# Will this change to a Trainium2 kernel pass its check?

The kernel runs 3 model parts in a row (sdxl, openelm, qwen317) on the 8 cores of one Trainium2 chip. It is written with Tile and Bass and kept as a source tree under src/, which a build step joins into one file. The check builds it, runs it in the instruction-level simulator with the race detector on, and compares the outputs with a reference. The source before the change passes.

## The change

~~~diff
--- a/src/openelm/plan.py
+++ b/src/openelm/plan.py
@@ -13,7 +13,7 @@
     ("e_wo", 53248, [128, 6, 1536], BF16, "s_ag", "e_attn"),
     ("e_wg", 71680, [128, 12, 448], BF16, "s_rs", "e_ffn"),
     ("e_wu", 82432, [128, 12, 448], BF16, "s_rs", "e_ffn"),
-    ("e_wdn", 93184, [128, 4, 1536], BF16, "e_ag", "e_ffn"),
+    ("e_wdn", 93184, [128, 4, 1536], BF16, "e_kv", "e_ffn"),
     ("e_tab", 207360, [96, 4, 5, 32], F32, "s_ffn", "e_in"),
     ("e_mask", 209920, [128, 256], BF16, "s_ffn", "e_attn"),
     ("permE", 210432, [128, 128], BF16, "setup", "q_in"),
--- a/src/qwen317/plan.py
+++ b/src/qwen317/plan.py
@@ -5,9 +5,9 @@
     "q_sum": [("sums", (2, 3), ()), ("spare", (4,), ())],
 }
 REGIONS = [
-    ("q_wg", 0, [128, 16, 768], BF16, "e_kv", "q_ffn"),
+    ("q_wg", 0, [128, 16, 768], BF16, "s_rs", "q_ffn"),
     ("q_wu", 24576, [128, 16, 768], BF16, "e_ag", "q_ffn"),
-    ("q_wdn", 105472, [128, 6, 2048], BF16, "e_rs", "q_ffn"),
+    ("q_wdn", 105472, [128, 6, 2048], BF16, "e_ag", "q_ffn"),
     ("pickQ", 211136, [128, 64], F32, "s_ffn", "q_sum"),
     ("q_hR", 147456, [128, 8, 192], BF16, "q_ag", "q_ffn"),
     ("q_rsR", 156672, [64, 8, 512], BF16, "q_rs", "q_sum"),
--- a/src/schedule.py
+++ b/src/schedule.py
@@ -25,7 +25,7 @@
         setup.load(k)
         attn.run(k)
         attn.exchange(k)
-        stream.go("wco1", "gate", "up", sent=["opS0", "opS1", "ckvS"])
+        stream.go("wco1", "gate", "up", sent=["opS0", "opS1a", "opS1b", "ckvS"])
         rows.run(k)
         ffn.gather(k)
         setup.burst(k, "small_tables", k.pool, tables.small_loads(k))
@@ -33,16 +33,15 @@
         ffn.run(k)
         ffn.exchange(k)
         hand_over.finish(k)
-        stream.go("e_up", sent=["rsS0", "rsS1", "rsS2", "rsS3a", "rsS3b"])
+        stream.go("e_up", "q_gate0", sent=["rsS0", "rsS1", "rsS2", "rsS3a", "rsS3b"])
         with e_qkv.exchange(k):
             hand_over.run(k)
-        stream.go("q_gate0", "q_gate1", sent=["e_kvS"])
+        stream.go("q_gate1", "e_down", sent=["e_kvS"])
         e_attn.run(k)
         e_ffn.gather(k)
-        stream.go("e_down", "q_up0", "q_up1", sent=["e_hS"])
+        stream.go("q_up0", "q_up1", "q_down0", sent=["e_hS"])
         with e_ffn.exchange(k):
             e_ffn.run(k)
-        stream.go("q_down0", sent=["e_rsS0", "e_rsS1a", "e_rsS1b"])
         q_intake.run(k)
         q_ffn.gather(k)
         q_intake.own_out(k)
--- a/src/sdxl/attn.py
+++ b/src/sdxl/attn.py
@@ -6,6 +6,8 @@
 from src.common.warm import warm
 from src.sdxl import cross_kv
 from src.sdxl.config import SLOTS
+CHUNKS = ((("opS0", 0, 0, 512), ("opS0", 512, 512, 512), ("opS0", 1024, 1024, 256)),
+          (("opS1a", 0, 0, 512), ("opS1a", 512, 512, 128), ("opS1b", 0, 640, 512), ("opS1b", 512, 1152, 128)))
 class Heads:
     def __init__(self, s):
         self.s = s
@@ -65,19 +67,18 @@
         self.mixed = s.pe.did(inst)
         order = lambda ap, axes: ap.rearrange(f"p ({axes}) -> p r m t", r=8, m=2)
         self.mixes[i] = s.act.take(s.pe, self.mixed, order(t["mixS"][0:m, i, :], "m r t"), order(mp[0:m, :], "r m t"))
-    def project(self, m, slots):
-        s, t, used = self.s, self.s.k.t, {}
-        for n, ps in enumerate(t.banks("attn", f"out{m}")):
-            a, width = 512 * n, min(512, 1280 - 512 * n)
+    def project(self, m, slots, only=range(4)):
+        s, t = self.s, self.s.k.t
+        for n, (ps, (name, at, a, width)) in enumerate(zip(t.banks("attn", f"out{m}"), CHUNKS[m])):
+            if n not in only:
+                continue
             for i in slots:
                 s.pe.wait(s.act, self.mixes[i])
                 rows = SLOTS[i]
                 inst = s.pe.eng.matmul(ps[:, 0:width], t["mixS"][0:rows, i, 128 * m:128 * m + 128], t["s_wo"][0:rows, i, a:a + width], start=i == 0, stop=i == 2)
             if slots[-1] == 2:
                 lane = (s.dve, s.act)[(n + m) % 2]
-                used[lane.name] = lane, lane.take(s.pe, s.pe.did(inst), t[f"opS{m}"][:, a:a + width], ps[:, 0:width])
-        for lane, n in used.values():
-            s.ready(lane, n, t[f"opS{m}"])
+                s.ready(lane, lane.take(s.pe, s.pe.did(inst), t[name][:, at:at + width], ps[:, 0:width]), t[name])
 def run(k):
     with section(k, "attn") as s:
         for lane in (s.act, s.dve):
@@ -92,19 +93,21 @@
             heads.scores(u)
             if u < 4:
                 warm(s, 1 + u % 2, "attn")
-            source.go((0, 0, 0, 0, 3, 3, 2, 3, 3, 2)[u])
+            source.go((0, 0, 0, 3, 3, 3, 2, 3, 2, 0)[u])
+            if u > 7:
+                heads.project(0, (0,), (u - 8,))
             heads.normalize(u - 1)
             heads.turn(u - 2)
             if u == 6:
                 heads.mix(0)
         heads.normalize(9)
         put = source.take()
-        warm(s, 3, "attn")
+        warm(s, 3, "attn", "idle")
         heads.turn(8)
         heads.mix(1)
         heads.turn(9)
         s.pe.wait(s.act, max(put, heads.exp[9]))
-        heads.project(0, (0,))
+        heads.project(0, (0,), (2,))
         heads.mix(2)
         heads.project(0, (1,))
         heads.project(0, (2,))
@@ -116,5 +119,5 @@
         s.finished(s.dve, "P", "PT", "st2", *k.pair)
 def exchange(k):
     t = k.t
-    send_groups(k, [(sums_to_owners(t["opR"], [(m, 0, t[f"opS{m}"]) for m in range(2)], 2), [t["opR"][:]]), cross_kv.sends(k)])
+    send_groups(k, [(sums_to_owners(t["opR"], [(0, 0, t["opS0"]), (1, 0, t["opS1a"]), (1, 640, t["opS1b"])], 2), [t["opR"][:]]), cross_kv.sends(k)])
 
--- a/src/sdxl/ffn.py
+++ b/src/sdxl/ffn.py
@@ -37,7 +37,7 @@
     t = k.t
     with section(k, "sdxl_ffn") as s:
         s.act.eng.preload_act_table(Act.Gelu_apprx_tanh)
-        warm(s, 18, "ffn")
+        warm(s, 22, "ffn")
         clear(s, t["y0R"])
         make_orders(s)
         tables.make(s)
--- a/src/sdxl/plan.py
+++ b/src/sdxl/plan.py
@@ -2,8 +2,8 @@
 BANKS = {
     "ln1": [("turned", (0, 1, 2), ()), ("vectors", (7,), ()), ("spare", (6,), ())],
     "qkv": [("spare", (6,), ()), ("k", (4, 5), ()), ("v", (7, 0), ()), ("q", (1, 2), ()), ("last", (3,), ()), ("mem", (4, 5), ("k",))],
-    "attn": [("scores", (0, 1), ()), ("turned", (2, 3), ()), ("mixed", (4, 5, 4), ()), ("spare", (7,), ()), ("product", (6,), ()),
-             ("out0", (0, 1, 7), ("scores", "spare")), ("out1", (3, 5, 6), ("turned", "mixed", "product")), ("idle", (2,), ("turned",))],
+    "attn": [("scores", (0, 1), ()), ("turned", (2, 3), ()), ("mixed", (4, 4, 4), ()), ("spare", (7,), ()), ("product", (6,), ()),
+             ("out0", (5, 7, 6), ("product", "spare")), ("out1", (0, 1, 3, 2), ("scores", "turned")), ("idle", (4,), ("mixed",))],
     "rows": [("sums", (0, 1), ()), ("spread", (2, 3, 4, 5), ()), ("vectors", (7,), ()), ("small", (2,), ("spread",)),
              ("turned", (3, 2), ("spread", "small")), ("spare", (6,), ())],
     "cross": [("keys_turned", (7, 6), ()), ("queries", (4, 5, 7), ("keys_turned",)), ("scores", (0, 1, 2), ()),
@@ -17,7 +17,8 @@
     ("s_wv", 12800, [128, 10, 320], BF16, "setup", "s_self"),
     ("s_wckv", 19200, [128, 2, 16, 160], BF16, "setup", "s_self"),
     ("s_wo", 29440, [128, 3, 1280], BF16, "setup", "s_self"),
-    *((f"opS{m}", 47360 + 2560 * m, [128, 1280], BF16, "s_self", "s_mix") for m in range(2)),
+    ("opS0", 47360, [128, 1280], BF16, "s_self", "s_mix"),
+    *((f"opS1{c}", 49920 + 1280 * i, [128, 640], BF16, "s_self", "s_mix") for i, c in enumerate("ab")),
     ("s_wcq", 60160, [128, 10, 1280], BF16, "setup", "s_cq"),
     ("s_wco", 85760, [128, 10, 1280], BF16, "setup", "s_rows"),
     ("s_wg", 0, [128, 10, 640], BF16, "s_mix", "s_ffn"),
~~~

## Review

The change alters the first step of three weight regions in two plan files, reassigns PSUM banks and splits opS1 in a third, and issues three stream pieces in earlier calls of stream.go. How does schedule.py order the phases and the stream pieces before the change?

~~~text
$ cat -n src/schedule.py | sed -n '1,55p'
1	from src.common import consts, setup
2	from src.common.order import section
3	from src.common.stream import Stream
4	from src.openelm import attn as e_attn, ffn as e_ffn, hand_over, loads as e_loads, plan as e_plan, qkv as e_qkv, tables
5	from src.qwen317 import ffn as q_ffn, intake as q_intake, loads as q_loads, plan as q_plan
6	from src.sdxl import attn, ffn, loads as s_loads, plan as s_plan, qkv, rows
7	STEPS = ["setup", "s_self", "s_ckv", "s_mix", "s_oproj", "s_cq", "s_rows", "s_ag", "s_ffn", "s_rs", "e_in", "e_kv", "e_attn", "e_ag", "e_ffn", "e_rs",
8	         "q_in", "q_ag", "q_ffn", "q_rs", "q_sum", "end"]
9	def plan(k):
10	    for table in (consts.REGIONS, s_plan.REGIONS, e_plan.REGIONS, q_plan.REGIONS):
11	        k.t.place_all(table)
12	    for table in (s_plan.BANKS, e_plan.BANKS, q_plan.BANKS):
13	        k.t.plan_banks(table)
14	    return Stream(k, s_loads.loads(k) | e_loads.loads(k) | q_loads.loads(k))
15	def run(k):
16	    stream = plan(k)
17	    with k.tc.manual_schedule():
18	        stream.go("x", "qkv")
19	        stream.go("ckv", "wo", "wcq0", "wcq1", "wco0")
20	        setup.load_first(k)
21	        with section(k, "constants") as s:
22	            consts.make(s)
23	        qkv.run(k)
24	        qkv.exchange(k)
25	        setup.load(k)
26	        attn.run(k)
27	        attn.exchange(k)
28	        stream.go("wco1", "gate", "up", sent=["opS0", "opS1", "ckvS"])
29	        rows.run(k)
30	        ffn.gather(k)
31	        setup.burst(k, "small_tables", k.pool, tables.small_loads(k))
32	        stream.go("down", "e_qkv", "e_wo", sent=["h3S"])
33	        ffn.run(k)
34	        ffn.exchange(k)
35	        hand_over.finish(k)
36	        stream.go("e_up", sent=["rsS0", "rsS1", "rsS2", "rsS3a", "rsS3b"])
37	        with e_qkv.exchange(k):
38	            hand_over.run(k)
39	        stream.go("q_gate0", "q_gate1", sent=["e_kvS"])
40	        e_attn.run(k)
41	        e_ffn.gather(k)
42	        stream.go("e_down", "q_up0", "q_up1", sent=["e_hS"])
43	        with e_ffn.exchange(k):
44	            e_ffn.run(k)
45	        stream.go("q_down0", sent=["e_rsS0", "e_rsS1a", "e_rsS1b"])
46	        q_intake.run(k)
47	        q_ffn.gather(k)
48	        q_intake.own_out(k)
49	        q_intake.send_out(k)
50	        stream.go("q_down1", sent=["q_hS"])
51	        hand_over.store_out(k)
52	        q_intake.store_out(k)
53	        q_ffn.run(k)
54	        q_ffn.exchange(k)
55	        q_ffn.finish(k)
~~~

The schedule shows section(k, name) around engine work, imported from src/common/order.py. How do did, wait, take, ready and finished work there?

~~~text
$ cat -n src/common/order.py | sed -n '1,56p'
1	from contextlib import contextmanager
2	from concourse import mybir
3	class Lane:
4	    def __init__(self, name, eng, sem):
5	        self.name, self.eng, self.sem = name, eng, sem
6	        self.start()
7	    def start(self):
8	        self.n, self.seen = 0, {}
9	    def did(self, inst):
10	        inst.then_inc(self.sem, 1)
11	        self.n += 1
12	        return self.n
13	    def wait(self, lane, n=None):
14	        n = lane.n if n is None else n
15	        if self.seen.get(lane.name, 0) < n:
16	            self.eng.wait_ge(lane.sem, n)
17	            self.seen[lane.name] = n
18	    def copy(self, out, src, scale=None):
19	        if self.name == "act":
20	            return self.did(self.eng.copy(out, src) if scale is None else self.eng.activation(out, src, mybir.ActivationFunctionType.Copy, scale=scale))
21	        if scale is None:
22	            return self.did(self.eng.tensor_copy(out, src))
23	        return self.did(self.eng.tensor_scalar(out=out, in0=src, scalar1=scale, scalar2=None, op0=mybir.AluOpType.mult))
24	    def take(self, pe, n, out, src, scale=None):
25	        self.wait(pe, n)
26	        return self.copy(out, src, scale)
27	class Section:
28	    def __init__(self, k, done):
29	        self.k, self.done, self.last, self.sealed = k, done, [], []
30	        self.pe, self.act, self.dve, self.pool = (k.lanes[n] for n in ("pe", "act", "dve", "pool"))
31	        for lane in k.lanes.values():
32	            lane.start()
33	    def ready(self, lane, n, *tensors):
34	        self.done.setdefault((lane.sem, n), []).extend(t[:] for t in tensors)
35	    def finished(self, lane, *tensors):
36	        self.last.append((lane, [self.k.t[t] if isinstance(t, str) else t for t in tensors]))
37	    def early(self, lane, reads=(), writes=()):
38	        for nop, tensors in ((lane.eng.keepalive_nop, reads), (lane.eng.clobber_nop, writes)):
39	            if tensors:
40	                nop([lane.eng.lower_ap((self.k.t[t] if isinstance(t, str) else t)[:]) for t in tensors])
41	    def seal(self, *lanes):
42	        self.sealed += lanes
43	    def close(self):
44	        for lane in self.sealed:
45	            mark = self.k.t["seal_" + lane.name]
46	            lane.did(lane.eng.copy(mark[:], self.k.t["epsc"][0:1, 0:1]) if lane.name == "act" else lane.eng.memset(mark[:], 0.0))
47	            self.finished(lane, mark)
48	        for lane, tensors in self.last:
49	            self.ready(lane, lane.n, *tensors)
50	@contextmanager
51	def section(k, name):
52	    done = {}
53	    with k.tc.tile_critical(name=name, done=done):
54	        s = Section(k, done)
55	        yield s
56	        s.close()
~~~

The change reworks the project step of src/sdxl/attn.py and the attn bank plan in src/sdxl/plan.py. How does the section before the change order the matrix products, the banks and the evacuations?

~~~text
$ cat -n src/sdxl/attn.py | sed -n '1,80p'
1	from src.common.arena import BF16
2	from src.common.consts import make_pairs
3	from src.common.exchange import send_groups, sums_to_owners
4	from src.common.order import section
5	from src.common.softmax import divide, exponentials, minus_max
6	from src.common.warm import warm
7	from src.sdxl import cross_kv
8	from src.sdxl.config import SLOTS
9	class Heads:
10	    def __init__(self, s):
11	        self.s = s
12	        self.exp, self.norm, self.turned, self.put, self.mixes = {}, {}, {}, {}, {}
13	    def cols(self, u):
14	        st = self.s.k.t["st2"]
15	        return st[:, 3 * u:3 * u + 1], st[:, 3 * u + 1:3 * u + 2], st[:, 3 * u + 2:3 * u + 3]
16	    def scores(self, u):
17	        s, t = self.s, self.s.k.t
18	        hd, j = u // 2, u % 2
19	        i, rows, cols = hd // 2, slice(64 * (hd % 2), 64 * (hd % 2) + 64), slice(128 * j, 128 * j + 128)
20	        q, *keys = (t[x][:] for x in ("qT2", "kTo2", "kTr2")) if hd == 4 else (t[x][rows, i, :] for x in ("qT", "kTo", "kTr"))
21	        ps, (nmax, tot, _) = t.bank("attn", "scores", u % 2), self.cols(u)
22	        if u > 1:
23	            s.pe.wait(s.act, self.exp[u - 2])
24	        for half in range(2):
25	            inst = s.pe.eng.matmul(ps[:, 256 * half:256 * half + 256], q[:, cols], keys[half], start=True, stop=True)
26	        n = minus_max(s, s.pe.did(inst), ps, nmax)
27	        if u >= 4:
28	            s.act.wait(s.pe, self.turned[u - 4])
29	        self.exp[u] = exponentials(s, n, [ps], [t["P"][:, u % 4, :]], nmax, tot)
30	    def normalize(self, u):
31	        _, tot, inv = self.cols(u)
32	        self.norm[u] = divide(self.s, self.exp[u], [self.s.k.t["P"][:, u % 4, :]], tot, inv)
33	    def turn(self, u):
34	        s, t, hd, j = self.s, self.s.k.t, u // 2, u % 2
35	        pt = t.bank("attn", "turned", hd % 2).bitcast(BF16).rearrange("p (k n) -> p k n", k=4)
36	        s.pe.wait(s.dve, self.norm[u])
37	        if hd >= 2:
38	            s.pe.wait(*self.put[hd - 2])
39	        for kt in range(4):
40	            inst = s.pe.eng.transpose(pt[:, kt, 128 * j:128 * j + 128], t["P"][:, u % 4, 128 * kt:128 * kt + 128], t["ident"][:, :])
41	        self.turned[u] = s.pe.did(inst)
42	        if hd == 4:
43	            lane, cols = (s.act, s.dve)[j], slice(128 * j, 128 * j + 128)
44	            n = lane.take(s.pe, self.turned[u], t["PT"][:, 2, :, cols], pt[:, :, cols])
45	            if j:
46	                self.put[hd] = lane, n
47	            else:
48	                s.pe.wait(lane, n)
49	        elif j:
50	            lane = s.dve if hd % 2 else s.act
51	            if hd >= 2:
52	                lane.wait(s.pe, self.mixed)
53	            self.put[hd] = lane, lane.take(s.pe, self.turned[u], t["PT"][:, hd % 2], pt)
54	    def mix(self, i):
55	        s, t, m = self.s, self.s.k.t, SLOTS[i]
56	        heads = range(2 * i, 2 * i + m // 64)
57	        for hd in heads:
58	            s.pe.wait(*self.put[hd])
59	        mp = t.bank("attn", "mixed", i)[:, 0:256]
60	        for kt in range(4):
61	            v = (t["vo"], t["vr"])[kt // 2][:, kt % 2, :]
62	            for hd in heads:
63	                p = 64 * (hd % 2)
64	                inst = s.pe.eng.matmul(mp[p:p + 64, :], v[:, 64 * hd:64 * hd + 64], t["PT"][:, (0, 1, 0, 1, 2)[hd], kt, :], start=kt == 0, stop=kt == 3)
65	        self.mixed = s.pe.did(inst)
66	        order = lambda ap, axes: ap.rearrange(f"p ({axes}) -> p r m t", r=8, m=2)
67	        self.mixes[i] = s.act.take(s.pe, self.mixed, order(t["mixS"][0:m, i, :], "m r t"), order(mp[0:m, :], "r m t"))
68	    def project(self, m, slots):
69	        s, t, used = self.s, self.s.k.t, {}
70	        for n, ps in enumerate(t.banks("attn", f"out{m}")):
71	            a, width = 512 * n, min(512, 1280 - 512 * n)
72	            for i in slots:
73	                s.pe.wait(s.act, self.mixes[i])
74	                rows = SLOTS[i]
75	                inst = s.pe.eng.matmul(ps[:, 0:width], t["mixS"][0:rows, i, 128 * m:128 * m + 128], t["s_wo"][0:rows, i, a:a + width], start=i == 0, stop=i == 2)
76	            if slots[-1] == 2:
77	                lane = (s.dve, s.act)[(n + m) % 2]
78	                used[lane.name] = lane, lane.take(s.pe, s.pe.did(inst), t[f"opS{m}"][:, a:a + width], ps[:, 0:width])
79	        for lane, n in used.values():
80	            s.ready(lane, n, t[f"opS{m}"])
~~~

attn.py lines 68 to 80 showed the old projection; the lines from 81 on were not shown. How do lines 81 to 119 order the loop, the put wait and the closing of the section?

~~~text
$ cat -n src/sdxl/attn.py | sed -n '81,119p'
81	def run(k):
82	    with section(k, "attn") as s:
83	        for lane in (s.act, s.dve):
84	            s.early(lane, reads=(k.pair[0],), writes=("st2", "P"))
85	        make_pairs(s)
86	        heads, source = Heads(s), cross_kv.Products(s)
87	        heads.scores(0)
88	        heads.scores(1)
89	        warm(s, 8, "attn")
90	        heads.normalize(0)
91	        for u in range(2, 10):
92	            heads.scores(u)
93	            if u < 4:
94	                warm(s, 1 + u % 2, "attn")
95	            source.go((0, 0, 0, 0, 3, 3, 2, 3, 3, 2)[u])
96	            heads.normalize(u - 1)
97	            heads.turn(u - 2)
98	            if u == 6:
99	                heads.mix(0)
100	        heads.normalize(9)
101	        put = source.take()
102	        warm(s, 3, "attn")
103	        heads.turn(8)
104	        heads.mix(1)
105	        heads.turn(9)
106	        s.pe.wait(s.act, max(put, heads.exp[9]))
107	        heads.project(0, (0,))
108	        heads.mix(2)
109	        heads.project(0, (1,))
110	        heads.project(0, (2,))
111	        heads.project(1, (0, 1, 2))
112	        warm(s, 4, "attn", "idle")
113	        s.finished(s.pe, "qT", "kTo", "kTr", "qT2", "kTo2", "kTr2", "vo", "vr", "P", "PT", "ident", "mixS", "s_wo", "memT", "s_wckv")
114	        s.seal(s.act, s.dve)
115	        s.finished(s.act, "P", "PT", "mixS", "st2", "epsc", *k.pair)
116	        s.finished(s.dve, "P", "PT", "st2", *k.pair)
117	def exchange(k):
118	    t = k.t
119	    send_groups(k, [(sums_to_owners(t["opR"], [(m, 0, t[f"opS{m}"]) for m in range(2)], 2), [t["opR"][:]]), cross_kv.sends(k)])
~~~

The change alters the argument list of source.go, which the attention loop takes from src/sdxl/cross_kv.py. Which banks and waits does cross_kv use for each counted step, and what does take return?

~~~text
$ cat -n src/sdxl/cross_kv.py | sed -n '1,29p'
1	from src.common.arena import BF16
2	from src.sdxl.config import CKV, KT_MEM
3	RUN = 4
4	def turn(s, half):
5	    t, n = s.k.t, KT_MEM // 2
6	    ps = t.bank("qkv", "mem", half).bitcast(BF16).rearrange("p (k n) -> p k n", k=n)
7	    for i in range(n):
8	        g, j = divmod(n * half + i, RUN)
9	        first = 128 * RUN * g + j
10	        inst = s.pe.eng.transpose(ps[:, i, :], t["mem"][:, first:128 * RUN * (g + 1):RUN], t["ident"][:, :])
11	    s.act.take(s.pe, s.pe.did(inst), t["memT"][:, n * half:n * half + n, :], ps)
12	class Products:
13	    def __init__(self, s):
14	        self.s, self.i = s, 0
15	        self.ps = s.k.t.bank("attn", "product")[:, 0:2 * CKV]
16	    def go(self, n):
17	        s, t = self.s, self.s.k.t
18	        for kk in range(self.i, min(self.i + n, KT_MEM)):
19	            inst = s.pe.eng.matmul(self.ps.rearrange("p (a n) -> p a n", a=2), t["memT"][:, kk, :], t["s_wckv"][:, :, kk, :], start=kk == 0, stop=kk == KT_MEM - 1)
20	            if kk == KT_MEM - 1:
21	                self.made = s.pe.did(inst)
22	        self.i += n
23	    def take(self):
24	        n = self.s.act.take(self.s.pe, self.made, self.s.k.t["ckvS"][:, :], self.ps)
25	        self.s.ready(self.s.act, n, self.s.k.t["ckvS"])
26	        return n
27	def sends(k):
28	    t = k.t
29	    return [(t[dst][:], t["ckvS"][:, CKV * i:CKV * i + CKV], "repeat", "R p f -> S p R f", {}) for i, dst in enumerate(("ckR", "cvR"))], [t["ckR"][:], t["cvR"][:]]
~~~

Lines 101 to 106 make the PE wait for max(put, exp[9]), and cross_kv.py lines 23 to 26 return the activation lane's count of the ckvS copy. Hazard A: with mixed on (4, 4, 4), mix(2) may overwrite bank 4 before the ACT copy counted by mixes[1] has read it. Hazard B concerns banks 5, 7, 6 and 0 to 3 of out0 and out1. What waits do the softmax helpers add?

~~~text
$ cat -n src/common/softmax.py | sed -n '1,16p'
1	from src.common.kernel import Act, Alu, AX
2	def minus_max(s, n, ps, out):
3	    s.dve.wait(s.pe, n)
4	    return s.dve.did(s.dve.eng.tensor_reduce(out=out, in_=ps, axis=AX.X, op=Alu.max, negate=True))
5	def exponentials(s, n, ps, P, nmax, tot):
6	    s.act.wait(s.dve, n)
7	    for b, (src, out) in enumerate(zip(ps, P)):
8	        n = s.act.did(s.act.eng.activation(out, src, Act.Exp, bias=nmax[:, b:b + 1], accum_out=tot[:, b:b + 1]))
9	    return n
10	def divide(s, n, P, tot, inv):
11	    dve = s.dve
12	    dve.wait(s.act, n)
13	    dve.wait(dve, dve.did(dve.eng.reciprocal(inv, tot)))
14	    for b, out in enumerate(P):
15	        n = dve.did(dve.eng.tensor_scalar(out=out, in0=out, scalar1=inv[:, b:b + 1], scalar2=None, op0=Alu.mult))
16	    return n
~~~

Softmax lines 1 to 16 add DVE waits on the PE, on ACT and on the DVE itself, and an ACT wait on the DVE. For hazard B, which bank and operands does warm use, and does it wait on any lane?

~~~text
$ cat -n src/common/warm.py | sed -n '1,6p'
1	def warm(s, n, stage, use="spare"):
2	    ident = s.k.t["ident"]
3	    moving = ident[:, :].unsqueeze(1).broadcast_to([128, 4, 128])
4	    bank = s.k.t.bank(stage, use)
5	    for _ in range(n):
6	        s.pe.eng.matmul(bank, ident[:, :], moving, start=True, stop=True)
~~~

warm.py line 6 writes its bank from the PE with no wait of warm's own. Hazard A needs the rule by which the check judges a PSUM bank that one engine reads while another rewrites it. Which pages in docs speak of the race detector and of happens-before order?

~~~text
$ grep -rnE 'race.?detect|happens.before|vector.clock|data race|detect_race' docs
(library or docs, not printed)
~~~

The grep in docs pointed to memories/02-psum.md lines 189 and 206 for bank conflicts. Does that page call two accesses a conflict by missing order, and for which partitions?

~~~text
$ cat -n docs/trainium-docs/memories/02-psum.md | sed -n '178,225p'
(library or docs, not printed)
~~~

The PSUM page states that unordered accesses by two engines to one bank and 32-partition quadrant are reported. Which lines of the Tile page state the rules for done and what Tile leaves unordered inside a tile_critical?

~~~text
$ grep -rnE 'done=|inside (a|the) .*critical|hand-written wait' docs/trainium-docs/programming-models/02-tile.md
(library or docs, not printed)
~~~

The Tile page said at line 118 that Tile adds no waits between the instructions of a tile_critical body. Hazard A rests on whether an unordered pair is reported by missing order or only on coincidence in time. Where does lib/concourse name PsumBankConflict?

~~~text
$ grep -rnE PsumBankConflict lib/concourse
(library or docs, not printed)
~~~

The grep pointed to race_detector.pyi line 44. Does that stub define the conflict by missing order or by coincidence in time?

~~~text
$ cat -n lib/concourse/race_detector.pyi | sed -n '1,75p'
(library or docs, not printed)
~~~

The stub at lines 44 to 49 gives two cases: accesses by two engines to one PSUM bank and 32-partition quadrant that no order separates, or writes to it by two Tensor Engine matmuls of different row tiles. The first is a matter of missing order. Worked through on attn.py lines 101 to 109, mix(2) rewrites bank 4 with no PE wait for mixes[1]. Hazard A stands open to the detector. How does the check judge the changed kernel?

## Verdict

1. The change sets mixed to banks (4, 4, 4), moves out0 to (5, 7, 6) and out1 to (0, 1, 3, 2), splits opS1 and moves weight pieces.
2. Product banks: bank 5 has no other use in the attn plan; warm on bank 7 stops after u = 3; the PE's wait for turn(8)'s copy covers banks 0, 1 and 6; put[3] and put[4] in mix cover banks 3 and 2.
3. Bank 4, mix(0) to mix(1): project at u = 8 waits for mixes[0]. This reuse of bank 4 is closed.
4. Bank 4, mix(1) to mix(2): ACT reads bank 4 for mixes[1] (line 67). Previously mix(1) used bank 5. Now the PE meets turn(9), the wait for max(put, exp[9]), whose counts both precede mixes[1], project(0, (0,), (2,)), which needs mixes[0] only, and then put[4] on DVE, whose copy waits for turned[9] on the PE, not for ACT. The wait for mixes[1] comes in project(0, (1,)), after mix(2).
5. Tile adds no waits between the section's own instructions, and the detector reports unordered accesses by two engines to one bank and quadrant. This weighs most: a data race.

Forecast: data race.

## The check

~~~text
tile_stack_sdxl_openelm_qwen317.py: 41 modules, 1683 lines
E   concourse.bass_interp.WorkerRaceCondition: Worker process crashed during simulation: 1 (exit code 1), 2 (exit code 1), 3 (exit code 1), 4 (exit code 1), 5 (exit code 1), 6 (exit code 1), 7 (exit code 1), 8 (exit code 1)
E   Worker 1 raised bass_rust.PsumBankConflict: PSUM bank conflict (core 0): PE WRITE(pair2) and the earlier Activation READ(pair2) both use PSUM bank 4, partitions 0-31, and nothing orders them: the earlier instruction is Activation instruction #33 and engine PE is only synchronized with Activation instructions through #32. Two engines may not access one 2048-byte PSUM bank within the same 32-partition quadrant at the same time, reads included and whether or not their bytes overlap (here partitions 0-127 on Activation and 0-63 on PE): the bank is one single-ported RAM per partition and the hardware does not arbitrate. On trn2 the NEFF runs to completion and NRT reports TRAINIUM_NC_ERROR_TYPE_PSUM_COLLISION (NRT_EXEC_COMPLETED_WITH_ERR, code 1004), a colliding read can return corrupted data and a colliding Activation or DVE write is mostly dropped; measured for every pairing of a PE write, an Activation read or write and a DVE read or write in one block, clean across quadrants and across banks. Order the two with a semaphore wait, or put them on different banks. (neuron-cc's schedule
E   Prior Instruction I-2319 : ACT TensorCopy wait:S[lane_pe]>=38 out=[dt.bfloat16@timed_kernel/mixS_152_set+256:[[768, 128], [16, 8], [128, 2], [1, 16]]] in=[dt.float32@pair2_set:[[1024, 128], [1, 256]]]  update:S[lane_act]++1 layer=timed_kernel
E   Current Instruction I-2329 :  PE Matmult wait:S[lane_dve]>=61 out=[dt.float32@pair2_set:[[1024, 64], [1, 256]]] in=[dt.bfloat16@timed_kernel/PT_151_set+2048:[[3072, 128], [1, 256]], dt.bfloat16@timed_kernel/vo_148_set+256:[[640, 128], [1, 64]]] start_tensor_calc=True stop_tensor_calc=False tile_size=(128, 64) tile_position=(0, 0)  layer=timed_kernel
E   Prior READ AP: PhysicalAccessPattern(ap=[[1024, 128], [1, 256]], offset=0, dtype=dt.float32, dynamic_ap_info=None, memref='pair2', memsetref='pair2_set', shape_register=None, bass_ap=None)
E   Current WRITE AP: PhysicalAccessPattern(ap=[[1024, 64], [1, 256]], offset=0, dtype=dt.float32, dynamic_ap_info=None, memref='pair2', memsetref='pair2_set', shape_register=None, bass_ap=None)
E   Prior Instruction Traceback:
E     File "test_sim_stack_sdxl_openelm_qwen317.py", line 1161, in test_tile_stack_sdxl_openelm_qwen317
E       _rtest()
E     File "test_sim_stack_sdxl_openelm_qwen317.py", line 867, in test_tile_stack_sdxl_openelm_qwen317
E       _ret = tile_stack_sdxl_openelm_qwen317_kernel(tc, ins, outs)
E     File "src/main.py:13, in tile_stack_sdxl_openelm_qwen317_kernel
E       schedule__run(common_kernel__Kernel(tc, ins, outs, schedule__STEPS))
E     File "src/schedule.py:26, in schedule__run
E       sdxl_attn__run(k)
E     File "src/sdxl/attn.py:107, in sdxl_attn__run
E       heads.mix(1)
E     File "src/sdxl/attn.py:69, in mix
E       self.mixes[i] = s.act.take(s.pe, self.mixed, order(t["mixS"][0:m, i, :], "m r t"), order(mp[0:m, :], "r m t"))
E     File "src/common/order.py:26, in take
E       return self.copy(out, src, scale)
E     File "src/common/order.py:20, in copy
E       return self.did(self.eng.copy(out, src) if scale is None else self.eng.activation(out, src, common_order__mybir.ActivationFunctionType.Copy, scale=scale))
E   Current Instruction Traceback:
E     File "test_sim_stack_sdxl_openelm_qwen317.py", line 1161, in test_tile_stack_sdxl_openelm_qwen317
E       _rtest()
E     File "test_sim_stack_sdxl_openelm_qwen317.py", line 867, in test_tile_stack_sdxl_openelm_qwen317
E       _ret = tile_stack_sdxl_openelm_qwen317_kernel(tc, ins, outs)
E     File "src/main.py:13, in tile_stack_sdxl_openelm_qwen317_kernel
E       schedule__run(common_kernel__Kernel(tc, ins, outs, schedule__STEPS))
E     File "src/schedule.py:26, in schedule__run
E       sdxl_attn__run(k)
E     File "src/sdxl/attn.py:111, in sdxl_attn__run
E       heads.mix(2)
E     File "src/sdxl/attn.py:66, in mix
E       inst = s.pe.eng.matmul(mp[p:p + 64, :], v[:, 64 * hd:64 * hd + 64], t["PT"][:, (0, 1, 0, 1, 2)[hd], kt, :], start=kt == 0, stop=kt == 3)
E   (The other workers' errors are in this exception's `raised`, and on stderr.)
1 failed
~~~

## Finding the cause

The check answered with PsumBankConflict on bank 4 between the ACT copy of mix(1) and the PE product of mix(2), ACT instruction 33 being unknown to the PE, which knows up to 32. Bank 0 is free of scores before mix(2) through the PE's wait for turn(8)'s copy. Does a mixed plan of (4, 4, 0) remove the conflict and pass?

The message names a PE write to bank 4 by mix(2) against the ACT read of bank 4 by the copy in mix(1), attn.py lines 66 and 69. ACT instruction 33 is that copy; the PE is synchronized with ACT only through 32. The change set mixed to (4, 4, 4) in sdxl/plan.py, whereas mix(1) used bank 5 before. Between them the PE meets the wait for max(put, exp[9]), whose counts both precede that of the copy, and its own wait for put[4] of DVE; the wait for mixes[1] stands in project(0, (1,)), after mix(2). Giving mix(2) bank 0 needs no further wait: the PE's wait for turn(8)'s copy frees the scores there, and project(0, (2,)) waits for mixes[2] before project(1, ...) writes bank 0.

~~~diff
--- a/src/sdxl/plan.py
+++ b/src/sdxl/plan.py
@@ -2,8 +2,8 @@
 BANKS = {
     "ln1": [("turned", (0, 1, 2), ()), ("vectors", (7,), ()), ("spare", (6,), ())],
     "qkv": [("spare", (6,), ()), ("k", (4, 5), ()), ("v", (7, 0), ()), ("q", (1, 2), ()), ("last", (3,), ()), ("mem", (4, 5), ("k",))],
-    "attn": [("scores", (0, 1), ()), ("turned", (2, 3), ()), ("mixed", (4, 4, 4), ()), ("spare", (7,), ()), ("product", (6,), ()),
-             ("out0", (5, 7, 6), ("product", "spare")), ("out1", (0, 1, 3, 2), ("scores", "turned")), ("idle", (4,), ("mixed",))],
+    "attn": [("scores", (0, 1), ()), ("turned", (2, 3), ()), ("mixed", (4, 4, 0), ("scores",)), ("spare", (7,), ()), ("product", (6,), ()),
+             ("out0", (5, 7, 6), ("product", "spare")), ("out1", (0, 1, 3, 2), ("scores", "turned", "mixed")), ("idle", (4,), ("mixed",))],
     "rows": [("sums", (0, 1), ()), ("spread", (2, 3, 4, 5), ()), ("vectors", (7,), ()), ("small", (2,), ("spread",)),
              ("turned", (3, 2), ("spread", "small")), ("spare", (6,), ())],
     "cross": [("keys_turned", (7, 6), ()), ("queries", (4, 5, 7), ("keys_turned",)), ("scores", (0, 1, 2), ()),
~~~

The conflict on bank 4 should go away, since mix(1) and mix(2) use different banks, and bank 0 is ordered by the PE's wait for turn(8)'s copy and by mixes[2]. The kernel likely passes; the lost sent entry of the e_rsS tiles is the remaining open point.

~~~text
tile_stack_sdxl_openelm_qwen317.py: 41 modules, 1683 lines
Relative error of output 0 in the simulator: 4.892e-03
Relative error of output 1 in the simulator: 6.228e-03
Relative error of output 2 in the simulator: 7.330e-03
1 passed
~~~

## Why

In src/sdxl/plan.py the change set mixed to banks (4, 4, 4), so in src/sdxl/attn.py mix(2) wrote the bank that the ACT copy of mix(1) reads, with nothing ordering the two. The latest ACT count the PE had waited for was turn(8)'s copy, which precedes mix(1)'s copy; put[4], awaited in mix(2), is a DVE copy. The wait for mixes[1] stands in project(0, (1,)), after mix(2). The check raised PsumBankConflict on bank 4, naming ACT instruction 33 against PE synchronization through 32. With only the attn bank plan altered, mixed now being (4, 4, 0), the next run passed.

In these versions, a mix that reused an earlier mix's bank held where the PE had already waited for the ACT copy of the last mix there, and failed where that wait came after the reuse.

Read before the verdict: src/schedule.py:1-55, src/common/order.py:1-56, src/sdxl/attn.py:1-80, src/sdxl/attn.py:81-119, src/sdxl/cross_kv.py:1-29, src/common/softmax.py:1-16, src/common/warm.py:1-6, docs/trainium-docs/memories/02-psum.md:178-225, lib/concourse/race_detector.pyi:1-75.
